# Will this change to a Trainium2 kernel pass its check?

The kernel runs 3 model parts in a row (pe, gru, lumina) on the 8 cores of one Trainium2 chip. It is written with Tile and Bass and kept as a source tree under src/, which a build step joins into one file. The check builds it, runs it in the instruction-level simulator with the race detector on, and compares the outputs with a reference. The source before the change passes.

## The change

~~~diff
--- a/src/gru/layer.py
+++ b/src/gru/layer.py
@@ -1,6 +1,7 @@
 from src.common import tables
 from src.common.lines import Batch
-from src.gru import load, output, steps
+from src.gru import load, output, state, steps
+from src.gru.config import KC
 def prefetch(k):
     up = k.up_done
     for items, mark in ((load.input_weights(k), up[0]), (load.recurrent_weights(k), up[3]), (load.output_weights(k), up[5])):
@@ -12,9 +13,18 @@
         k.pool.after(line, mark)
     load.small(k, batch)
     return batch
-def run(k, y, small, between=()):
-    sb = k.sb
-    g = steps.run(k, y, small, between)
+class Entry:
+    def __init__(self, k, small):
+        self.k, self.g, self.small, self.spread = k, steps.Steps(), small, None
+    def chunk(self, c, mark):
+        if c == 0:
+            steps.first_state(self.k, self.g, self.small)
+        if c < KC:
+            self.spread = state.spread_input(self.k, c, mark)
+        self.last = mark
+def run(k, entry, between=()):
+    sb, g = k.sb, entry.g
+    steps.run(k, g, entry.spread, entry.last, between)
     tables.use(k, tables.ATTENTION)
     late = output.rows(k, g, 4, 2, 0, [(k.dve, g.mul_n[5])], sb.g_y1[:, 1])
     return g, late, lambda: output.rows(k, g, 0, 4, 2, [(k.act, g.sig_z[5])], sb.g_y1[:, 0])
--- a/src/gru/state.py
+++ b/src/gru/state.py
@@ -1,14 +1,12 @@
 from src.common.names import P
 from src.gru.config import EACH, FIRST_BLOCK, KC, SEQ, STEPS
 BANK_A, BANK_B = 5, 6
-def spread_input(k, y):
-    nc, sb = k.nc, k.sb
-    k.dve.after(k.dve, y[KC - 1])
-    for c in range(KC):
-        src = sb.pe_y0[:, c, SEQ * FIRST_BLOCK : SEQ * (FIRST_BLOCK + STEPS)].rearrange("p (s b) -> p s b", b=SEQ)
-        dst = sb.g_xT[:, c].rearrange("p s (two b) -> p s two b", two=2)
-        inst = nc.vector.tensor_copy(dst, src.unsqueeze(2).broadcast_to([P, STEPS, 2, SEQ]))
-    return k.dve.mark(inst)
+def spread_input(k, c, mark):
+    sb = k.sb
+    src = sb.pe_y0[:, c, SEQ * FIRST_BLOCK : SEQ * (FIRST_BLOCK + STEPS)].rearrange("p (s b) -> p s b", b=SEQ)
+    dst = sb.g_xT[:, c].rearrange("p s (two b) -> p s two b", two=2)
+    k.dve.after(k.dve, mark)
+    return k.dve.mark(k.nc.vector.tensor_copy(dst, src.unsqueeze(2).broadcast_to([P, STEPS, 2, SEQ])))
 def compact(k, g, s):
     k.dve.after(k.act, g.heads[s + 1])
     k.dve.after(k.dve, g.tails[s + 1])
--- a/src/gru/steps.py
+++ b/src/gru/steps.py
@@ -21,12 +21,14 @@
             rhs = by_gate[:, cols, EACH * j : EACH * (j + 1)]
             inst = nc.tensor.matmul(out[32 * j : 32 * j + 32, 0:n], lhsT=k.sb.k_ones[0:1, 0:32], rhs=rhs, start=False, stop=True, skip_group_check=True)
     return k.pe.mark(inst)
-def input_part(k, g, s):
-    sb, x = k.sb, k.sb.g_xT[:, :, s]
+def input_r(k, g, s):
+    sb = k.sb
     k.pe.after(k.dve, g.mul_n.get(s - 2))
-    products(k, x, sb.g_w_in, "r", sb.bank(BANKS_A[s % 2]), True, sb.g_b_in[:, :])
+    products(k, sb.g_xT[:, :, s], sb.g_w_in, "r", sb.bank(BANKS_A[s % 2]), True, sb.g_b_in[:, :])
+def input_zn(k, g, s):
+    sb = k.sb
     k.pe.after(k.act, g.sig_z.get(s - 2))
-    return products(k, x, sb.g_w_in, "z n", sb.bank(BANKS_B[s % 2]), True, sb.g_b_in[:, :])
+    return products(k, sb.g_xT[:, :, s], sb.g_w_in, "z n", sb.bank(BANKS_B[s % 2]), True, sb.g_b_in[:, :])
 def keep_xn(k, g, s, mark):
     sb = k.sb
     k.act.after(k.pe, mark)
@@ -63,30 +65,31 @@
     g.new[s] = k.dve.mark(k.nc.vector.tensor_add(sb.g_h[:, (s + 1) % 2], sb.g_n[:, :], sb.g_u[:, :]))
     k.act.after(k.dve, g.new[s])
     k.dve.after(k.dve, g.new[s])
-def run(k, y, small, between):
-    nc, sb = k.nc, k.sb
-    g = Steps()
+def first_state(k, g, small):
     small.done(k.dve)
     small.done(k.pe)
-    first = k.dve.mark(nc.vector.tensor_copy(sb.g_h[:, 0], sb.g_hb[:, :]))
-    g.turned[0], g.heads[0], g.tails[0] = state.turn(k, 0, [(k.dve, y[7])])
-    spread = state.spread_input(k, y)
+    first = k.dve.mark(k.nc.vector.tensor_copy(k.sb.g_h[:, 0], k.sb.g_hb[:, :]))
+    g.turned[0], g.heads[0], g.tails[0] = state.turn(k, 0, [])
+    k.dve.after(k.dve, first)
+def run(k, g, spread, y_last, between):
     for i in range(2):
         k.stream.wait(k.pe, f"g_w_in{i}")
     k.pe.after(k.dve, spread)
-    k.dve.after(k.dve, first)
-    keep_xn(k, g, 0, input_part(k, g, 0))
+    k.pe.after(k.dve, y_last)
+    input_r(k, g, 0)
+    keep_xn(k, g, 0, input_zn(k, g, 0))
     for i in range(8):
         k.stream.wait(k.pe, f"g_w_back{i}")
     for s in range(STEPS):
         ready = gates(k, g, s, state_part(k, g, s))
         if s + 1 < STEPS:
-            mark = input_part(k, g, s + 1)
+            mark = input_zn(k, g, s + 1)
         if s < len(between):
             between[s]()
         g.turned[s + 1], g.heads[s + 1], g.tails[s + 1] = state.turn(k, s + 1, [(k.dve, ready)])
         keep_state(k, g, s)
         if s + 1 < STEPS:
+            input_r(k, g, s + 1)
             keep_xn(k, g, s + 1, mark)
         g.compact[s] = state.compact(k, g, s)
     return g
--- a/src/lumina/attention.py
+++ b/src/lumina/attention.py
@@ -10,7 +10,7 @@
     for h in range(HEADS):
         ps = sb.bank(BANKS_MAX[h])
         for t in range(TILES):
-            inst = nc.tensor.matmul(ps[:, t * TOKENS : (t + 1) * TOKENS], lhsT=sb.l_qa[0:64, h, t * P : (t + 1) * P], rhs=sb.l_ka[0:64, h], start=True, stop=True)
+            inst = nc.tensor.matmul(ps[:, t * TOKENS : (t + 1) * TOKENS], lhsT=sb.l_qa[:, h, t * P : (t + 1) * P], rhs=sb.l_ka[:, h], start=True, stop=True)
         k.dve.after(k.pe, k.pe.mark(inst))
         maxima[h] = k.dve.mark(nc.vector.reduce_max(out=sb.l_m2[:, 2 * h : 2 * h + 2], in_=ps.rearrange("p (t n) -> p t n", t=TILES), axis=AXIS.X))
     ring = softmax.Pass(BANK_ROWS)
@@ -20,7 +20,7 @@
         ps = sb.bank(BANKS_SCORE[h])
         k.pe.after(k.act, rows[h])
         for t in range(TILES):
-            inst = nc.tensor.matmul(ps[:, t * TOKENS : (t + 1) * TOKENS], lhsT=sb.l_ka[0:65, h, t * P : (t + 1) * P], rhs=sb.l_qa[0:65, h], start=True, stop=True)
+            inst = nc.tensor.matmul(ps[:, t * TOKENS : (t + 1) * TOKENS], lhsT=sb.l_ka[:, h, t * P : (t + 1) * P], rhs=sb.l_qa[:, h], start=True, stop=True)
         k.act.after(k.pe, k.pe.mark(inst))
         probs[h] = k.act.mark(nc.scalar.activation(out=sb.l_PT[:, h].rearrange("p t n -> p (t n)"), in_=ps, func=ACT.Exp, scale=SCALE))
     for h in range(HEADS):
--- a/src/lumina/enter.py
+++ b/src/lumina/enter.py
@@ -3,7 +3,7 @@
 from src.common.names import ALU, P
 from src.lumina import load, mod
 from src.lumina.config import EPS, KC, SHIFT_A, XC
-BANK_X, BANK_N, BANKS_ANGLES = 5, 6, (0, 1)
+BANK_X, BANK_N, BANKS_ANGLES = 5, 6, (4, 7)
 def turn(k, rows, mark, bank, out, copier):
     ps = k.sb.bank_bf(bank)[:, 0 : XC * 32]
     k.pe.after(*mark)
@@ -33,15 +33,21 @@
     k.pool.after(k.dve, turn(k, sb.l_n[0:32, :], (k.dve, n), BANK_N, sb.l_nT[:, :, :], k.dve))
     k.x.gather("nall", sb.l_nall[:, :, :, :].rearrange("p r c t -> p r (c t)"), sb.l_nT[:, :, :].rearrange("p c t -> p (c t)"), (k.pool, "mod"))
     return x
-def prepare(k):
-    nc, sb = k.nc, k.sb
+def load_angles(k):
     batch = Batch(k.tc, "l_angles")
+    k.pool.after(k.pe, k.down_done)
     load.angles(k, batch)
-    nc.vector.memset(sb.l_va[:, :, :, :], 1.0)
-    ones = k.dve.mark(nc.vector.memset(sb.l_ka[64:65, :, :], 1.0))
+    return batch
+def tables(k, batch):
+    sb = k.sb
     batch.done(k.pool)
     jobs = [(sb.l_angn[:, i], out[:, :].rearrange("p (c s b) -> p s c b", s=2, b=16)) for i, out in enumerate((sb.l_cosT, sb.l_sinT))]
-    return rope.tables(k, jobs, sb.l_angx, BANKS_ANGLES), ones
+    return rope.tables(k, jobs, sb.l_angx, BANKS_ANGLES)
+def blank(k):
+    nc, sb = k.nc, k.sb
+    nc.vector.memset(sb.l_qa[64:128, :, :], 0.0)
+    nc.vector.memset(sb.l_ka[64:128, :, :], 1.0)
+    return k.dve.mark(nc.vector.memset(sb.l_va[:, :, :, :], 1.0))
 def spread(k, gains):
     nc, sb = k.nc, k.sb
     k.x.arrived(k.dve, "nall")
--- a/src/lumina/layer.py
+++ b/src/lumina/layer.py
@@ -10,18 +10,21 @@
     def __init__(self, k):
         self.k, self.mark = k, None
         self.silu = mod.condition(k)
+        self.batch, self.angles = enter.load_angles(k), None
     def part(self, first, count):
         self.mark = mod.columns(self.k, self.silu, first, count)
         if first + count == 9:
             mod.send(self.k, self.mark)
-    def calls(self):
-        return [lambda: None, lambda: None] + [lambda i=i: self.part(3 * i, 3) for i in range(3)]
-def run(k, g, late, early, y1):
+    def turn_angles(self):
+        self.angles = enter.tables(self.k, self.batch)
+    def calls(self, first):
+        return [first, self.turn_angles] + [lambda i=i: self.part(3 * i, 3) for i in range(3)]
+def run(k, g, late, early, angles, y1):
     sb = k.sb
     x = enter.norm_and_send(k, g, late)
     y1.send(k, 64, 32, sb.g_y1[0:32, 1], (k.act, late))
     y1.send(k, 0, 64, sb.g_y1[0:64, 0], (k.act, early()))
-    angles, ones = enter.prepare(k)
+    ones = enter.blank(k)
     h = enter.spread(k, mod.gains(k))
     turns, v = project.run(k, h, angles, ones)
     mixed = attention.run(k, turns, v)
--- a/src/lumina/plan.py
+++ b/src/lumina/plan.py
@@ -20,10 +20,10 @@
     ("l_nT", L0 + 1536, (P, 6, 32), BF, "l_in", "l_in"),
     ("l_nall", L0 + 2304, (P, 8, 6, 32), BF, "gru_out", "l_in"),
     ("l_xT", L1, (P, 6, 32), BF, "l_in", "l_wo"),
-    ("l_angn", L1 + 384, (P, 2, 2, 32), BF, "l_in", "l_in"),
-    ("l_angx", L0 + 5376, (P, 8, 2, 32, 2), BF, "l_in", "l_in"),
-    ("l_cosT", L1 + 640, (P, 256), BF, "l_in", "l_qkv"),
-    ("l_sinT", L1 + 1152, (P, 256), BF, "l_in", "l_qkv"),
+    ("l_angx", W0 + 84480, (P, 8, 2, 32, 2), BF, "gru", "gru"),
+    ("l_angn", W0 + 86528, (P, 2, 2, 32), BF, "gru", "gru"),
+    ("l_cosT", W0 + 86784, (P, 256), BF, "gru", "l_qkv"),
+    ("l_sinT", W0 + 87296, (P, 256), BF, "gru", "l_qkv"),
     ("l_recv", V0, (P, 8, 384), BF, "l_in", "l_down"),
     ("l_h2all", V0 + 6144, (P, 8, 12, 32), BF, "l_in", "l_ff"),
     ("l_hT", V0 + 12288, (P, 12, 256), BF, "l_in", "l_qkv"),
--- a/src/pe/attention.py
+++ b/src/pe/attention.py
@@ -63,6 +63,7 @@
         for which in range(2):
             k.pe.after(p.turns[i, which].adder, p.turns[i, which].done)
     k.pe.after(k.dve, p.values[last])
+    k.pe.after(k.pool, p.blank)
     tables.use(k, tables.ATTENTION)
     for unit in max_units(k, s, 0):
         unit()
--- a/src/pe/first.py
+++ b/src/pe/first.py
@@ -4,23 +4,22 @@
 LAST = {3: 0, 7: 1, 9: 2}
 def blank(k):
     nc, sb = k.nc, k.sb
-    nc.vector.memset(sb.pe_va[:, :, 64:192], 1.0)
-    nc.vector.memset(sb.pe_qa[64:128, :, :], 0.0)
-    m = k.dve.mark(nc.vector.memset(sb.pe_ka[64:128, :, :], 0.0))
-    k.dve.after(k.dve, m)
-    return k.dve.mark(nc.vector.memset(sb.pe_ka[64:65, :, :], 1.0))
+    k.pool.chain(nc.gpsimd.memset(sb.pe_va[:, :, 64:192], 1.0))
+    k.pool.chain(nc.gpsimd.memset(sb.pe_qa[64:128, :, :], 0.0))
+    return k.pool.chain(nc.gpsimd.memset(sb.pe_ka[64:128, :, :], 1.0))
 def run(k, loads):
     sb = k.sb
     n, p = norm.Norm(), project.Chunks()
-    blank(k)
     loads.consts.done(k.pe)
+    loads.angles.done(k.pool)
+    jobs = [(sb.pe_angn[:, i, c[0] : c[0] + c[1]], columns(out, c)) for c in CHUNKS for i, out in enumerate((sb.pe_cosT, sb.pe_sinT))]
+    tables = rope.tables(k, jobs, sb.pe_angx, (4, 5))
     norm.stats(k, n, 0, loads.x[0])
     norm.rows(k, n, 0)
     norm.stats(k, n, 1, loads.x[1])
     norm.rows(k, n, 1)
     norm.scale(k, n, 0)
     norm.turn(k, n, 0, (0, 1))
-    scaled, bias = project.fold(k, loads.qkv, loads.early)
     marks = {}
     for t in range(2, TILES + 4):
         if t < TILES:
@@ -30,9 +29,7 @@
             norm.scale(k, n, t - 1)
             norm.turn(k, n, t - 1, (0, 1))
         if t == 3:
-            loads.angles.done(k.pool)
-            jobs = [(sb.pe_angn[:, i, c[0] : c[0] + c[1]], columns(out, c)) for c in CHUNKS for i, out in enumerate((sb.pe_cosT, sb.pe_sinT))]
-            tables = rope.tables(k, jobs, sb.pe_angx, (4, 5))
+            scaled, bias = project.fold(k, loads.qkv, loads.early)
         i = LAST.get(t - 3)
         if i is not None:
             project.turn(k, p, i, CHUNKS[i], tables, k.dve if i == 2 else k.pool)
@@ -41,6 +38,6 @@
         if i is not None:
             marks[i] = project.products(k, p, i, CHUNKS[i], [(k.act, n.copied[t - 1]), (k.dve, scaled)])
             project.raw(k, p, i, CHUNKS[i][3], marks[i])
-    k.norms = n
+    k.norms, p.blank = n, blank(k)
     return p
 
--- a/src/pe/layer.py
+++ b/src/pe/layer.py
@@ -12,12 +12,12 @@
         self.x = [Batch(tc, f"x{t}") for t in range(TILES)]
 def start(k):
     loads = Loads(k)
+    load.angles(k, loads.angles)
+    consts.load(k, loads.consts)
     load.x_tiles(k, loads.x)
+    vectors.load_early(k, loads.early)
+    load.projection_weights(k, loads.qkv)
     vectors.load_late(k, loads.late)
-    consts.load(k, loads.consts)
-    load.projection_weights(k, loads.qkv)
-    vectors.load_early(k, loads.early)
-    load.angles(k, loads.angles)
     return loads
 def run(k):
     nc, sb = k.nc, k.sb
@@ -38,9 +38,10 @@
     tables.use(k, tables.GELU)
     act, x2_mark = mlp.up(k, h2)
     tables.use(k, tables.GATES)
+    for line in (k.act, k.dve):
+        k.x.departed(line, k.x.sent)
     gru_layer.prefetch(k)
     lumina_layer.prefetch_early(k)
-    small = gru_layer.small_loads(k, [(k.pe, k.wo_done)])
-    y = mlp.down(k, act, x2_mark)
-    return y, mlp.rows(k, y), small
+    entry = gru_layer.Entry(k, gru_layer.small_loads(k, [(k.pe, k.wo_done)]))
+    return mlp.down(k, act, x2_mark, entry.chunk), entry
 
--- a/src/pe/mlp.py
+++ b/src/pe/mlp.py
@@ -23,7 +23,7 @@
     bias = sb.v_bdls[:, :].unsqueeze(2).broadcast_to([P, KC, OWN])
     k.dve.after(k.dve, ready)
     return act, k.dve.mark(nc.vector.tensor_tensor(out=sb.pe_x2[:, :, :], in0=sb.pe_x2[:, :, :], in1=bias, op=ALU.add))
-def down(k, act, x2_mark):
+def down(k, act, x2_mark, follow):
     nc, sb = k.nc, k.sb
     y = {}
     for m in range(KC):
@@ -42,6 +42,7 @@
         y[m] = k.dve.mark(
             nc.vector.scalar_tensor_tensor(out=sb.pe_y0[:, m], in0=ps, scalar=vectors.col(k, "pe_ls_m", m), in1=sb.pe_x2[:, m], op0=ALU.mult, op1=ALU.add)
         )
+        follow(m, y[m])
     k.down_done = k.pe.n
     return y
 def rows(k, y):
@@ -52,9 +53,8 @@
         nc.tensor.transpose(a[:, m * P : (m + 1) * P], sb.pe_y0[:, m, 0:P], sb.k_ident[:, :])
         inst = nc.tensor.transpose(b[:, m * P : (m + 1) * P], sb.pe_y0[:, m, P:OWN], sb.k_ident[:, :])
     turned = k.pe.mark(inst)
-    for line in (k.act, k.dve):
-        line.after(k.pe, turned)
-        k.x.departed(line, k.x.sent)
+    k.act.after(k.pe, turned)
+    k.dve.after(k.pe, turned)
     wide = k.act.mark(nc.scalar.copy(sb.pe_y0n[:, 0], a))
     return wide, k.dve.mark(nc.vector.tensor_copy(sb.pe_y0n[0:32, 1], b))
 
--- a/src/schedule.py
+++ b/src/schedule.py
@@ -2,18 +2,20 @@
 from src.gru import layer as gru
 from src.lumina import layer as lumina
 from src.pe import layer as pe
+from src.pe import mlp
 def run(k):
     sb = k.sb
     y0, y1, y2 = Rows(k, "y0", 160, 1024), Rows(k, "y1", 96, 768), Rows(k, "y2", 32, 1536)
-    with k.tc.tile_critical(name="pe"):
-        y, (wide, narrow), small = pe.run(k)
-        y0.send(k, 0, 128, sb.pe_y0n[:, 0], (k.act, wide))
-        y0.send(k, 128, 32, sb.pe_y0n[0:32, 1], (k.dve, narrow))
-    with k.tc.tile_critical(name="gru_lumina"):
+    with k.tc.tile_critical(name="trunk"):
+        y, entry = pe.run(k)
         lumina.prefetch_late(k)
         beside = lumina.Beside(k)
-        g, late, early = gru.run(k, y, small, beside.calls())
-        rows = lumina.run(k, g, late, early, y1)
+        def rows_of_y0():
+            wide, narrow = mlp.rows(k, y)
+            y0.send(k, 0, 128, sb.pe_y0n[:, 0], (k.act, wide))
+            y0.send(k, 128, 32, sb.pe_y0n[0:32, 1], (k.dve, narrow))
+        g, late, early = gru.run(k, entry, beside.calls(rows_of_y0))
+        rows = lumina.run(k, g, late, early, beside.angles, y1)
         y2.send(k, 0, 32, sb.l_yn[:, :], (k.act, rows))
         k.x.departed(k.pool, k.x.sent)
         for out in (y0, y1, y2):
~~~

## Review

The diff moves mlp.rows out of the pe section into the GRU's between calls and makes mlp.down call follow(m, y[m]) inside its loop. This look at src/pe/mlp.py asks which PSUM banks, marks and waits down and rows use, since both may now run beside GRU code.

~~~text
$ cat -n src/pe/mlp.py | sed -n '1,62p'
1	from src.common import vectors
2	from src.common.names import ACT, ALU, P
3	from src.pe.config import HIDDEN, KC, OWN
4	from src.pe.plan import DN_HEAD
5	HC = HIDDEN // P
6	BANKS = (0, 1, 2, 3, 6, 7, 4, 5)
7	BANKS_ROWS = (6, 7)
8	def up(k, ready):
9	    nc, sb = k.nc, k.sb
10	    act = {}
11	    k.pe.after(k.dve, ready)
12	    for j in range(HC):
13	        ps = sb.bank(BANKS[j % 8])[:, 0:OWN]
14	        if j % 4 == 0:
15	            k.stream.wait(k.pe, f"w_up{j // 4}")
16	        k.pe.after(k.act, act.get(j - 8))
17	        for c in range(KC):
18	            inst = nc.tensor.matmul(ps, lhsT=sb.w_up[:, j // 4, c, (j % 4) * P : (j % 4 + 1) * P], rhs=sb.pe_h2[:, c], start=(c == 0), stop=(c == KC - 1))
19	        k.act.after(k.pe, k.pe.mark(inst))
20	        act[j] = k.act.mark(nc.scalar.activation(out=sb.pe_hid[:, j], in_=ps, func=ACT.Gelu_apprx_tanh, bias=vectors.col(k, "pe_b_up", j), scale=1.0))
21	        if j % 4 == 3:
22	            k.up_done[j // 4] = k.pe.n
23	    bias = sb.v_bdls[:, :].unsqueeze(2).broadcast_to([P, KC, OWN])
24	    k.dve.after(k.dve, ready)
25	    return act, k.dve.mark(nc.vector.tensor_tensor(out=sb.pe_x2[:, :, :], in0=sb.pe_x2[:, :, :], in1=bias, op=ALU.add))
26	def down(k, act, x2_mark):
27	    nc, sb = k.nc, k.sb
28	    y = {}
29	    for m in range(KC):
30	        ps = sb.bank(BANKS[m % 4])[:, 0:OWN]
31	        k.pe.after(k.act, act[24 + m % 4])
32	        k.pe.after(k.dve, y.get(m - 4))
33	        for j in range(HC):
34	            if m == 0:
35	                k.pe.after(k.act, act[j])
36	                if j % 4 == 0:
37	                    k.stream.wait(k.pe, f"w_dn{j // 4}")
38	            w = sb.w_dn[:, j] if j < DN_HEAD else sb.w_dn_tail[:, j - DN_HEAD]
39	            inst = nc.tensor.matmul(ps, lhsT=w[:, m * P : (m + 1) * P], rhs=sb.pe_hid[:, j], start=(j == 0), stop=(j == HC - 1))
40	        k.dve.after(k.pe, k.pe.mark(inst))
41	        k.dve.after(k.dve, x2_mark)
42	        y[m] = k.dve.mark(
43	            nc.vector.scalar_tensor_tensor(out=sb.pe_y0[:, m], in0=ps, scalar=vectors.col(k, "pe_ls_m", m), in1=sb.pe_x2[:, m], op0=ALU.mult, op1=ALU.add)
44	        )
45	    k.down_done = k.pe.n
46	    return y
47	def rows(k, y):
48	    nc, sb = k.nc, k.sb
49	    a, b = sb.bank_bf(BANKS_ROWS[0]), sb.bank_bf(BANKS_ROWS[1])[0:32]
50	    for m in range(KC):
51	        k.pe.after(k.dve, y[m])
52	        nc.tensor.transpose(a[:, m * P : (m + 1) * P], sb.pe_y0[:, m, 0:P], sb.k_ident[:, :])
53	        inst = nc.tensor.transpose(b[:, m * P : (m + 1) * P], sb.pe_y0[:, m, P:OWN], sb.k_ident[:, :])
54	    turned = k.pe.mark(inst)
55	    for line in (k.act, k.dve):
56	        line.after(k.pe, turned)
57	        k.x.departed(line, k.x.sent)
58	    wide = k.act.mark(nc.scalar.copy(sb.pe_y0n[:, 0], a))
59	    return wide, k.dve.mark(nc.vector.tensor_copy(sb.pe_y0n[0:32, 1], b))
~~~

Lines 6-7, 30 and 47-59 answer: down accumulates in banks 0 to 3, rows transposes into banks 6 and 7 and PE waits there for y[m] and nothing else. The diff shows BANK_B as 6 in src/gru/state.py. Which banks does state.turn write, and with which waits before and after?

~~~text
$ cat -n src/gru/state.py | sed -n '1,60p'
1	from src.common.names import P
2	from src.gru.config import EACH, FIRST_BLOCK, KC, SEQ, STEPS
3	BANK_A, BANK_B = 5, 6
4	def spread_input(k, y):
5	    nc, sb = k.nc, k.sb
6	    k.dve.after(k.dve, y[KC - 1])
7	    for c in range(KC):
8	        src = sb.pe_y0[:, c, SEQ * FIRST_BLOCK : SEQ * (FIRST_BLOCK + STEPS)].rearrange("p (s b) -> p s b", b=SEQ)
9	        dst = sb.g_xT[:, c].rearrange("p s (two b) -> p s two b", two=2)
10	        inst = nc.vector.tensor_copy(dst, src.unsqueeze(2).broadcast_to([P, STEPS, 2, SEQ]))
11	    return k.dve.mark(inst)
12	def compact(k, g, s):
13	    k.dve.after(k.act, g.heads[s + 1])
14	    k.dve.after(k.dve, g.tails[s + 1])
15	    return k.dve.mark(k.nc.vector.tensor_copy(k.sb.g_hC[:, :, s], k.sb.g_hT[:, :, s + 1, 0:SEQ]))
16	def turn(k, s, ready):
17	    nc, sb = k.nc, k.sb
18	    a, b = sb.bank_bf(BANK_A)[:, 0:P], sb.bank_bf(BANK_B)[:, 0:P]
19	    for line, mark in ready:
20	        k.pe.after(line, mark)
21	    first = k.pe.mark(nc.tensor.transpose(a, sb.g_hb[:, 0:P], sb.k_ident[:, :]))
22	    nc.tensor.transpose(b[0:64], sb.g_hb[:, P:EACH], sb.k_ident[:, :])
23	    second = k.pe.mark(nc.tensor.transpose(b[64:128], sb.g_hb[:, P:EACH], sb.k_ident[:, :]))
24	    k.act.after(k.pe, first)
25	    head = k.act.mark(nc.scalar.copy(sb.g_hT[:, 0:4, s], a.rearrange("p (j b) -> p j b", b=32)))
26	    tail = b.rearrange("p (pair odd b) -> p pair odd b", odd=2, b=32)
27	    k.dve.after(k.pe, second)
28	    nc.vector.tensor_copy(sb.g_hT[0:64, 4:6, s], tail[0:64, :, 0])
29	    return second, head, k.dve.mark(nc.vector.tensor_copy(sb.g_hT[64:128, 4:6, s], tail[64:128, :, 1]))
~~~

The diff calls between[0], now rows_of_y0, from src/gru/steps.py after input_zn and before state.turn(s + 1), and moves input_r behind keep_state. Which banks do gates, products and keep_xn use, and what does each engine wait for around that point?

~~~text
$ cat -n src/gru/steps.py | sed -n '1,80p'
1	from src.common.names import ACT, ALU
2	from src.gru import state
3	from src.gru.config import EACH, GROUPS, KC, STEPS
4	BANKS_A, BANKS_B = (0, 1), (2, 3)
5	GATES = {"r": slice(0, 1), "z": slice(1, 2), "r n": slice(0, 3, 2), "z n": slice(1, 3)}
6	class Steps:
7	    def __init__(self):
8	        self.sig_z, self.mul_n, self.copied, self.turned, self.heads, self.tails = {}, {}, {}, {}, {}, {}
9	        self.new, self.compact = {}, {}
10	def products(k, lhs, w, gates, out, start, bias=None):
11	    nc, cols = k.nc, GATES[gates]
12	    n = EACH * len(range(3)[cols])
13	    for c in range(KC):
14	        by_gate = w[:, c].rearrange("p (g n) -> p g n", g=3)
15	        for j in range(GROUPS):
16	            rhs = by_gate[:, cols, EACH * j : EACH * (j + 1)]
17	            inst = nc.tensor.matmul(out[32 * j : 32 * j + 32, 0:n], lhsT=lhs[:, c], rhs=rhs, start=start and c == 0, stop=c == KC - 1, skip_group_check=True)
18	    if bias is not None:
19	        by_gate = bias.rearrange("p (g n) -> p g n", g=3)
20	        for j in range(GROUPS):
21	            rhs = by_gate[:, cols, EACH * j : EACH * (j + 1)]
22	            inst = nc.tensor.matmul(out[32 * j : 32 * j + 32, 0:n], lhsT=k.sb.k_ones[0:1, 0:32], rhs=rhs, start=False, stop=True, skip_group_check=True)
23	    return k.pe.mark(inst)
24	def input_part(k, g, s):
25	    sb, x = k.sb, k.sb.g_xT[:, :, s]
26	    k.pe.after(k.dve, g.mul_n.get(s - 2))
27	    products(k, x, sb.g_w_in, "r", sb.bank(BANKS_A[s % 2]), True, sb.g_b_in[:, :])
28	    k.pe.after(k.act, g.sig_z.get(s - 2))
29	    return products(k, x, sb.g_w_in, "z n", sb.bank(BANKS_B[s % 2]), True, sb.g_b_in[:, :])
30	def keep_xn(k, g, s, mark):
31	    sb = k.sb
32	    k.act.after(k.pe, mark)
33	    k.act.after(k.dve, g.new.get(s - 2))
34	    g.copied[s] = k.act.mark(k.nc.scalar.copy(sb.g_xn[:, s % 2], sb.bank(BANKS_B[s % 2])[:, EACH : 2 * EACH]))
35	def state_part(k, g, s):
36	    sb, h = k.sb, k.sb.g_hT[:, :, s]
37	    k.pe.after(k.act, g.heads[s])
38	    k.pe.after(k.dve, g.tails[s])
39	    first = products(k, h, sb.g_w_back, "r n", sb.bank(BANKS_A[s % 2]), False)
40	    k.pe.after(k.act, g.copied[s])
41	    return first, products(k, h, sb.g_w_back, "z", sb.bank(BANKS_B[s % 2]), False)
42	def gates(k, g, s, marks):
43	    nc, sb = k.nc, k.sb
44	    a, b = sb.bank(BANKS_A[s % 2]), sb.bank(BANKS_B[s % 2])
45	    old = sb.g_h[:, s % 2]
46	    k.act.after(k.pe, marks[0])
47	    sig_r = k.act.mark(nc.scalar.activation(out=sb.g_r[:, :], in_=a[:, 0:EACH], func=ACT.Sigmoid))
48	    k.act.after(k.pe, marks[1])
49	    k.act.after(k.dve, g.new.get(s - 1))
50	    g.sig_z[s] = k.act.mark(nc.scalar.activation(out=sb.g_z[:, :], in_=b[:, 0:EACH], func=ACT.Sigmoid))
51	    k.dve.after(k.act, sig_r)
52	    g.mul_n[s] = k.dve.chain(nc.vector.tensor_mul(sb.g_t[:, :], sb.g_r[:, :], a[:, EACH : 2 * EACH]))
53	    k.act.after(k.dve, k.dve.mark(nc.vector.tensor_add(sb.g_t[:, :], sb.g_t[:, :], sb.g_xn[:, s % 2])))
54	    tanh = k.act.mark(nc.scalar.activation(out=sb.g_n[:, :], in_=sb.g_t[:, :], func=ACT.Tanh))
55	    k.dve.after(k.act, tanh)
56	    k.dve.chain(nc.vector.tensor_sub(sb.g_u[:, :], old, sb.g_n[:, :]))
57	    k.dve.after(k.act, g.sig_z[s])
58	    k.dve.chain(nc.vector.tensor_mul(sb.g_u[:, :], sb.g_u[:, :], sb.g_z[:, :]))
59	    k.dve.after(k.pe, g.turned[s])
60	    return k.dve.mark(nc.vector.tensor_add(sb.g_hb[:, :], sb.g_n[:, :], sb.g_u[:, :]))
61	def keep_state(k, g, s):
62	    sb = k.sb
63	    g.new[s] = k.dve.mark(k.nc.vector.tensor_add(sb.g_h[:, (s + 1) % 2], sb.g_n[:, :], sb.g_u[:, :]))
64	    k.act.after(k.dve, g.new[s])
65	    k.dve.after(k.dve, g.new[s])
66	def run(k, y, small, between):
67	    nc, sb = k.nc, k.sb
68	    g = Steps()
69	    small.done(k.dve)
70	    small.done(k.pe)
71	    first = k.dve.mark(nc.vector.tensor_copy(sb.g_h[:, 0], sb.g_hb[:, :]))
72	    g.turned[0], g.heads[0], g.tails[0] = state.turn(k, 0, [(k.dve, y[7])])
73	    spread = state.spread_input(k, y)
74	    for i in range(2):
75	        k.stream.wait(k.pe, f"g_w_in{i}")
76	    k.pe.after(k.dve, spread)
77	    k.dve.after(k.dve, first)
78	    keep_xn(k, g, 0, input_part(k, g, 0))
79	    for i in range(8):
80	        k.stream.wait(k.pe, f"g_w_back{i}")
~~~

state.py lines 18-23 show PE writing bank 6 with only the ready marks, and steps.py line 60 returns a DVE mark. mlp.py line 58 has ACT reading bank 6. Hazard named: turn(1) may overwrite bank 6 under that copy. Which waits do after, mark and chain in src/common/lines.py, imported in the diff, really issue?

~~~text
$ cat -n src/common/lines.py | sed -n '1,75p'
1	class Line:
2	    def __init__(self, tc, engine, name):
3	        self.e, self.name = engine, name
4	        self.sem = tc.alloc_semaphore(f"line_{name}")
5	        self.n = 0
6	        self.seen = {}
7	    def mark(self, inst):
8	        inst.then_inc(self.sem, 1)
9	        self.n += 1
10	        return self.n
11	    def chain(self, inst):
12	        value = self.mark(inst)
13	        self.after(self, value)
14	        return value
15	    def after(self, line, value):
16	        if value and self.seen.get(line.name, 0) < value:
17	            self.e.wait_ge(line.sem, value)
18	            self.seen[line.name] = value
19	class Batch:
20	    def __init__(self, tc, name):
21	        self.name, self.sem, self.n = name, tc.alloc_semaphore(f"batch_{name}"), 0
22	    def load(self, engine, out, in_):
23	        engine.dma_start(out=out, in_=in_).then_inc(self.sem, 16)
24	        self.n += 16
25	        return self
26	    def done(self, line):
27	        if line.seen.get(self.name, 0) < self.n:
28	            line.e.wait_ge(self.sem, self.n)
29	            line.seen[self.name] = self.n
~~~

The diff runs y0.send inside between[0] and moves departed ahead of gru_layer.prefetch. This look asks where send, departed, bank, bank_bf, tile_critical and the Rows class stand, to learn whether any of them makes PE wait for the ACT copy of mlp.py line 58.

~~~text
$ grep -rnE 'def (send|departed|bank|bank_bf|arrived|gather|tables|use)\b|class Rows|tile_critical|BANK[A-Z_]* *=|BANK[A-Z_]*, ' src
src/pe/output.py:4:BANKS = (0, 1, 2, 3)
src/pe/output.py:5:BANKS_NORM = (4, 5)
src/pe/output.py:47:        sb.k_eps[:, 0:1], BANKS_NORM, sb.pe_h2[:, :, :], lambda i: vectors.col(k, "pe_g_m", i), lambda i: vectors.col(k, "pe_b_m", i),
src/pe/mlp.py:6:BANKS = (0, 1, 2, 3, 6, 7, 4, 5)
src/pe/mlp.py:7:BANKS_ROWS = (6, 7)
src/pe/project.py:4:BANK_Q, BANK_K, BANKS_TURN, BANKS_V = 2, 3, (4, 5), (6, 7)
src/pe/project.py:38:    for which, bank in enumerate((BANK_Q, BANK_K)):
src/pe/project.py:53:    for which, bank in enumerate((BANK_Q, BANK_K)):
src/pe/attention.py:5:BANKS_MAX, BANKS_SCORE, BANKS_OUT = (0, 2), (4, 5), (6, 7)
src/gru/state.py:3:BANK_A, BANK_B = 5, 6
src/gru/steps.py:4:BANKS_A, BANKS_B = (0, 1), (2, 3)
src/schedule.py:8:    with k.tc.tile_critical(name="pe"):
src/schedule.py:12:    with k.tc.tile_critical(name="gru_lumina"):
src/common/arena.py:3:BANK = 512
src/common/arena.py:26:    def bank(self, first, count=1):
src/common/arena.py:28:    def bank_bf(self, first, count=1):
src/common/tables.py:5:def use(k, name):
src/common/results.py:2:class Rows:
src/common/results.py:6:    def send(self, k, at, n, src, ready):
src/common/results.py:11:    def arrived(self, k, line):
src/common/consts.py:11:def tables():
src/common/rope.py:2:def tables(k, jobs, wide, banks):
src/common/exchange.py:6:    def send(self, key, dst, src, behind=None, **pattern):
src/common/exchange.py:14:    def gather(self, key, dst, src, behind=None):
src/common/exchange.py:18:    def arrived(self, line, key):
src/common/exchange.py:23:    def departed(self, line, sent):
src/lumina/output.py:5:BANKS, BANK_SUM, BANKS_NORM = (0, 1, 2, 6), 7, (3, 4)
src/lumina/output.py:22:    att, mark = reduce.total(k, "att", BANK_SUM, [])
src/lumina/output.py:34:        KC, OWN, WIDTH, sb.k_eps[:, 1:2], BANKS_NORM, sb.l_h2[:, :, :], lambda i: sb.l_g2[:, i : i + 1], lambda i: mod.vector(k, SHIFT_M, i),
src/lumina/mlp.py:4:BANKS_GATE, BANKS_UP, BANKS_DOWN, BANK_SUM, BANK_ROWS = (0, 2), (1, 6), (3, 4, 5, 7), 0, 1
src/lumina/mlp.py:40:    ff, mark = reduce.total(k, "ff", BANK_SUM, [])
src/lumina/mlp.py:46:    ps = sb.bank_bf(BANK_ROWS, 2)[0:32]
src/lumina/project.py:4:BANKS_MEAN, BANKS_V = (3, 4, 5), (6, 7)
src/lumina/mod.py:4:BANK = 7
src/lumina/mod.py:24:def send(k, mark):
src/lumina/enter.py:6:BANK_X, BANK_N, BANKS_ANGLES = 5, 6, (0, 1)
src/lumina/enter.py:32:    x = turn(k, y, (k.act, rows_mark), BANK_X, sb.l_xT[:, :, :], k.act)
src/lumina/enter.py:33:    k.pool.after(k.dve, turn(k, sb.l_n[0:32, :], (k.dve, n), BANK_N, sb.l_nT[:, :, :], k.dve))
src/lumina/attention.py:4:BANKS_MAX, BANK_ROWS, BANKS_SCORE, BANKS_OUT = (3, 4, 5), (6, 7), (0, 1, 2), (3, 4, 5)
~~~

lines.py lines 15-18 show after waits only on the line and value it is given. So turn(1) waits for the DVE mark alone unless a call between makes PE wait. The last result placed Rows.send in src/common/results.py; does it, or its ready argument, make PE wait for wide?

~~~text
$ cat -n src/common/results.py | sed -n '1,30p'
1	from src.common.names import BF, CORES
2	class Rows:
3	    def __init__(self, k, name, rows, width):
4	        self.name, self.pieces = name, []
5	        self.buf = k.nc.dram_tensor(f"rows_{name}", [CORES, rows, width], BF)
6	    def send(self, k, at, n, src, ready):
7	        key = f"{self.name}_{at}"
8	        k.pool.after(*ready)
9	        k.x.send(key, self.buf[:, at : at + n, :], src, repeat="R p f -> S R p f")
10	        self.pieces.append(key)
11	    def arrived(self, k, line):
12	        for key in self.pieces:
13	            k.x.arrived(line, key)
14	        line.e.clobber_nop([line.e.lower_ap(self.buf[:, :, :])])
15	    def store(self, k, out, blocks, first):
16	        n = CORES * 16
17	        dst = out[first * n : (first + blocks) * n, :].rearrange("(i c b) d -> c i (b d)", c=CORES, b=16)
18	        src = self.buf[:, 16 * first : 16 * (first + blocks), :].rearrange("c (i b) d -> c i (b d)", b=16)
19	        k.nc.sync.dma_start(out=dst, in_=src)
~~~

The same grep lists bank and bank_bf in src/common/arena.py at lines 26 and 28, and BANK = 512. This look asks whether banks 6 of the two functions are the same bytes, so that the ACT copy in mlp.py line 58 and the transposes in state.py lines 22-23 truly overlap.

~~~text
$ cat -n src/common/arena.py | sed -n '1,45p'
1	from src.common.names import BF, F32, P
2	FIRST, END = 16512, 229344
3	BANK = 512
4	STAGES = ("start", "qkv", "att", "wo", "up", "down", "gru", "gru_out", "l_in", "l_qkv", "l_att", "l_wo", "l_ff", "l_down", "end")
5	WIDTH = {BF: 2, F32: 4}
6	def row_bytes(shape, dtype):
7	    n = WIDTH[dtype]
8	    for d in shape[1:]:
9	        n *= d
10	    return n
11	def clash(a, b):
12	    (_, at_a, shape_a, type_a, from_a, to_a), (_, at_b, shape_b, type_b, from_b, to_b) = a, b
13	    bytes_meet = at_a < at_b + row_bytes(shape_b, type_b) and at_b < at_a + row_bytes(shape_a, type_a)
14	    stage = STAGES.index
15	    return bytes_meet and stage(from_a) <= stage(to_b) and stage(from_b) <= stage(to_a)
16	class Arena:
17	    def __init__(self, nc, rows):
18	        self.rows = list(rows)
19	        for i, a in enumerate(self.rows):
20	            assert a[1] % 32 == 0 and FIRST + a[1] + row_bytes(a[2], a[3]) <= END, a
21	            for b in self.rows[:i]:
22	                assert not clash(a, b), (a, b)
23	        for name, at, shape, dtype, _, _ in self.rows:
24	            setattr(self, name, nc.alloc_sbuf_tensor_at(name, list(shape), dtype, offset=FIRST + at))
25	        self._psum = nc.alloc_psum_tensor("psum_banks", [P, 8 * BANK], F32)
26	    def bank(self, first, count=1):
27	        return self._psum[:, first * BANK : (first + count) * BANK]
28	    def bank_bf(self, first, count=1):
29	        return self.bank(first, count).bitcast(BF)
~~~

The diff moves departed(line, k.x.sent) for ACT and DVE from mlp.rows to before gru_layer.prefetch, and the grep put it in src/common/exchange.py line 23. Which semaphore does that wait test?

~~~text
$ cat -n src/common/exchange.py | sed -n '1,40p'
1	class Exchange:
2	    def __init__(self, tc, nc):
3	        self.tc, self.nc = tc, nc
4	        self.left, self.sent = tc.alloc_semaphore("exchange_left"), 0
5	        self.came = {}
6	    def send(self, key, dst, src, behind=None, **pattern):
7	        if behind:
8	            self.arrived(*behind)
9	        sem = self.tc.alloc_semaphore(f"came_{key}")
10	        self.nc.gpsimd.remote_dma_broadcast_einops(dst, src, sem, self.left, **pattern)
11	        self.sent += self.nc.gpsimd.remote_dma_broadcast_local_sem_inc
12	        self.came[key] = (sem, 16)
13	        return self.sent
14	    def gather(self, key, dst, src, behind=None):
15	        return self.send(key, dst, src, behind, repeat="R p f -> S p R f")
16	    def scatter(self, key, dst, src, behind=None):
17	        return self.send(key, dst, src, behind, rearrange="R p S f -> S p R f")
18	    def arrived(self, line, key):
19	        sem, value = self.came[key]
20	        if line.seen.get(key, 0) < value:
21	            line.e.wait_ge(sem, value)
22	            line.seen[key] = value
23	    def departed(self, line, sent):
24	        if line.seen.get("left", 0) < sent:
25	            line.e.wait_ge(self.left, sent)
26	            line.seen["left"] = sent
~~~

Rows.send makes the pool wait for wide, and departed tests exchange_left on ACT and DVE; neither makes PE wait, and both bank functions address the same bytes. Next hazard, from the plan hunk: which tiles lie at W0 or span down, gru and gru_out, and until which stage do pe_y0n and l_qa live?

~~~text
$ grep -rnE '^    \(".*("down"|"gru"|"gru_out"|W0 |pe_y0|l_qa|l_ka|l_va)|^[A-Z]+[0-9]?(, [A-Z0-9]+)* = [0-9(A-Z]' src
src/main.py:10:EIGHT = ("core_a", "core_b", "hbm")
src/pe/config.py:2:TOKENS, WIDTH, HIDDEN = 1280, 1024, 4096
src/pe/config.py:3:KC = WIDTH // P
src/pe/config.py:4:HEAD = 64
src/pe/config.py:5:TILES = TOKENS // P
src/pe/config.py:6:OWN = TOKENS // CORES
src/pe/config.py:7:SLOTS = 16
src/pe/config.py:8:EPS = 1e-5
src/pe/config.py:9:SCALE = 0.125
src/pe/config.py:10:CHUNKS = ((0, 4, 0, 512, 64, 0), (4, 4, 512, 512, 64, 64), (8, 2, 1024, 256, 32, 128))
src/pe/output.py:4:BANKS = (0, 1, 2, 3)
src/pe/mlp.py:5:HC = HIDDEN // P
src/pe/mlp.py:6:BANKS = (0, 1, 2, 3, 6, 7, 4, 5)
src/pe/plan.py:5:ROWS = (
src/pe/plan.py:9:    ("w_dn", W_DN, (P, DN_HEAD, 1024), BF, "start", "down"),
src/pe/plan.py:10:    ("w_dn_tail", W_DN + DN_HEAD * 2048, (P, 32 - DN_HEAD, 1024), BF, "att", "down"),
src/pe/plan.py:36:    ("pe_x2", A0, (P, 8, 160), F32, "wo", "down"),
src/pe/plan.py:42:    ("pe_hid", A0 + 29184, (P, 32, 160), BF, "up", "down"),
src/pe/plan.py:43:    ("pe_y0", A0 + 19200, (P, 8, 160), BF, "down", "gru_out"),
src/pe/plan.py:44:    ("pe_y0n", A0 + 21760, (P, 2, 1024), BF, "down", "gru"),
src/pe/attention.py:4:PIECES = ((0, 640), (640, 640))
src/gru/config.py:1:STEPS, SEQ, UNITS = 6, 16, 768
src/gru/config.py:2:GROUPS, EACH = 4, 192
src/gru/config.py:3:KC = 6
src/gru/plan.py:3:W0 = 4096
src/gru/plan.py:4:G0 = A0 + 29184 + 10240
src/gru/plan.py:5:ROWS = (
src/gru/plan.py:6:    ("g_w_in", W0, (P, 6, 2304), BF, "down", "gru"),
src/gru/plan.py:7:    ("g_w_back", W0 + 27648, (P, 6, 2304), BF, "down", "gru"),
src/gru/plan.py:8:    ("g_w_o", W0 + 55296, (P, 6, 768), BF, "down", "gru_out"),
src/gru/plan.py:9:    ("g_h", G0, (P, 2, 192), F32, "down", "gru"),
src/gru/plan.py:10:    ("g_hb", G0 + 1536, (P, 192), BF, "down", "gru"),
src/gru/plan.py:11:    ("g_hT", G0 + 1920, (P, 6, 7, 32), BF, "down", "gru_out"),
src/gru/plan.py:12:    ("g_xT", G0 + 4608, (P, 6, 6, 32), BF, "down", "gru_out"),
src/gru/plan.py:13:    ("g_b_in", G0 + 6912, (1, 2304), BF, "down", "gru"),
src/gru/plan.py:14:    ("g_b_o", G0 + 11520, (1, 768), BF, "down", "gru_out"),
src/gru/plan.py:15:    ("g_r", A0 + 25856, (P, 192), F32, "gru", "gru"),
src/gru/plan.py:16:    ("g_z", A0 + 26624, (P, 192), F32, "gru", "gru"),
src/gru/plan.py:17:    ("g_xn", A0 + 34688, (P, 2, 192), F32, "gru", "gru"),
src/gru/plan.py:18:    ("g_u", A0 + 28160, (P, 192), F32, "gru", "gru"),
(85 lines in all)
~~~

The grep of definitions put tables in src/common/rope.py line 2, and the diff now calls it from between[1] with banks 4 and 7. Which engines write and read those banks, and which waits stand before its first PE write, given that DVE reads bank 7 in mlp.py line 59?

~~~text
$ cat -n src/common/rope.py | sed -n '1,40p'
1	from src.common.names import ALU, P
2	def tables(k, jobs, wide, banks):
3	    nc, sb = k.nc, k.sb
4	    turned, copied = {}, {}
5	    for g, (angles, out) in enumerate(jobs):
6	        n, slot = angles.shape[1], 4 * (g % 2)
7	        k.pool.after(k.pe, turned.get(g - 2))
8	        for h in range(2):
9	            src = angles.unsqueeze(3).broadcast_to([P, n, 32, 2])
10	            spread = k.pool.mark(nc.gpsimd.tensor_copy(wide[:, slot : slot + n, h], src))
11	        ps = sb.bank_bf(banks[g % 2])
12	        k.pe.after(k.pool, spread)
13	        k.pe.after(k.act, copied.get(g - 2))
14	        for t in range(n):
15	            src = wide[:, slot + t].rearrange("p h i two -> p (h i two)")
16	            inst = nc.tensor.transpose(ps[:, t * P : (t + 1) * P], src, sb.k_ident[:, :])
17	        turned[g] = k.pe.mark(inst)
18	        k.act.after(k.pe, turned[g])
19	        copied[g] = k.act.mark(nc.scalar.copy(out, ps[:, 0 : n * P].rearrange("p (t c b) -> p t c b", c=8, b=16)))
20	    return copied[len(jobs) - 1]
21	class Turn:
22	    cos = sin = done = turned = None
23	def rotate(k, raw, raw_mark, n, cos, sin, bank, bank_free, t1, t2, before, outs, adder):
24	    nc, sb, r = k.nc, k.sb, Turn()
25	    r.adder = adder
26	    ps = sb.bank(bank)[:, 0:n]
27	    for line in (k.pe, k.pool):
28	        line.after(*raw_mark)
29	    k.pe.after(*bank_free)
30	    r.turned = k.pe.mark(nc.tensor.matmul(ps, lhsT=sb.k_turn[:, :], rhs=raw, start=True, stop=True))
31	    if before:
32	        k.pool.after(before.adder, before.done)
33	        k.dve.after(before.adder, before.done)
34	    r.cos = k.pool.mark(nc.gpsimd.tensor_mul(t1, raw, cos))
35	    k.dve.after(k.pe, r.turned)
36	    r.sin = k.dve.mark(nc.vector.tensor_mul(t2, ps, sin))
37	    adder.after(k.pool, r.cos)
38	    adder.after(k.dve, r.sin)
39	    for rows, dst in outs:
40	        inst = adder.e.tensor_tensor(out=dst, in0=t1[rows], in1=t2[rows], op=ALU.add)
~~~

rope.tables writes banks with PE waits on the pool and earlier copies alone; state_part(1) waiting for tails[1], after narrow on DVE, closes bank 7. The plan keeps pe_y0n from down to gru; the cut listing did not show l_qa. Does the race detector described in the docs cover PSUM reads by ACT against PE writes?

~~~text
$ grep -rnE '[Rr]ace (detector|check)|race.*(PSUM|psum)|(PSUM|psum).*race|tile_critical' docs
(library or docs, not printed)
~~~

With one critical section named trunk, waits that stood between pe and gru_lumina may be lost for the prefetches and for l_angx, l_qa and l_va. This look asks which of src/lumina's lines wait on down_done, and where those tiles lie and until when.

~~~text
$ grep -rnE 'down_done|prefetch_late|l_qa"|l_ka"|l_va"|l_angx"|^[A-Z]+0, |[A-Z][01] = |"gru"' src/lumina
src/lumina/layer.py:6:def prefetch_late(k):
src/lumina/layer.py:8:        k.stream.push(key, out, in_, [(k.pe, k.down_done)])
src/lumina/plan.py:3:W0 = 68608
src/lumina/plan.py:4:V0 = 4096
src/lumina/plan.py:5:L0, L1 = A0, A0 + 29184 + 18048
src/lumina/plan.py:9:    ("l_w_mod", W0 + 19968, (P, 12, 1152), BF, "gru", "gru"),
src/lumina/plan.py:10:    ("l_w_gate", W0 + 47616, (P, 12, 512), BF, "gru", "l_ff"),
src/lumina/plan.py:11:    ("l_w_up", W0 + 59904, (P, 12, 512), BF, "gru", "l_ff"),
src/lumina/plan.py:12:    ("l_w_down", W0 + 72192, (P, 4, 1536), BF, "gru", "l_down"),
src/lumina/plan.py:13:    ("l_silu", 3264, (P, 12), BF, "start", "gru"),
src/lumina/plan.py:14:    ("l_modown", 3296, (P, 9), F32, "start", "gru"),
src/lumina/plan.py:18:    ("l_th", 3776, (P, 12), F32, "start", "gru"),
src/lumina/plan.py:24:    ("l_angx", L0 + 5376, (P, 8, 2, 32, 2), BF, "l_in", "l_in"),
src/lumina/plan.py:36:    ("l_qa", V0 + 30720, (P, 3, 256), BF, "l_in", "l_att"),
src/lumina/plan.py:37:    ("l_ka", V0 + 32256, (P, 3, 256), BF, "l_in", "l_att"),
src/lumina/plan.py:38:    ("l_va", V0 + 33792, (P, 2, 3, 128), BF, "l_in", "l_att"),
~~~

The psum page says unordered accesses by two engines to one bank and quadrant are reported, and the Tile page says that inside the body of a critical section Tile puts no waits of its own between one instruction and another. The lumina grep shows prefetch_late waiting for down_done; l_qa lies from 34816, inside g_w_back, and the order of its memset stays unread. Does the ACT copy against turn(1) in bank 6 decide the check?

## Verdict

1. The change merges both critical sections and runs mlp.rows as between[0], after gates(0) and input_zn(1), directly before state.turn(1). Formerly rows preceded the section boundary and the GRU.
2. Bank 6, decisive: mlp.py lines 49-54 transpose into banks 6 and 7; line 58 lets ACT copy bank 6. state.py lines 18-23 then let PE write bank 6 again, columns 0 to 127, inside the copied range. Its wait is ready, the DVE mark of steps.py line 60, issued in gates(0) before the copy. lines.py lines 15-18 wait only on the named line. Rows.send (results.py line 8) makes the pool wait for wide, not PE. The next PE wait on ACT, heads[1] in state_part(1), follows the writes. Nothing orders copy and overwrite.
3. Earlier bank 6 readers: down waits for act[j] for each j (mlp.py lines 33-35), and state_part(0) waits for tails[0] before rows. Closed.
4. Bank 7: narrow precedes tails[1] on DVE, and state_part(1) waits for tails[1] before rope.tables runs at step 1. Closed.
5. l_angx at 68608+84480=153088 starts where l_w_down ends, 68608+72192+12288. The diff's load_angles waits for down_done. pe_y0n ends at A0+25856, where g_r begins. Closed.
6. Open, weighed lower: the pool's pe blanks, the l_qa memset over g_w_back, the earlier departed waits. The outcome is likely a race report on bank 6.

Forecast: data race.

## The check

~~~text
tile_stack_pe_gru_lumina.py: 42 modules, 1589 lines
E   concourse.bass_interp.WorkerRaceCondition: Worker process crashed during simulation: 1 (exit code 1), 2 (exit code 1), 3 (exit code 1), 4 (exit code 1), 5 (exit code 1), 6 (exit code 1), 7 (exit code 1), 8 (exit code 1)
E   Worker 1 raised bass_rust.PsumBankConflict: PSUM bank conflict (core 0): Activation READ(psum_banks) and the earlier DVE READ(psum_banks) both use PSUM bank 6, partitions 0-31, and nothing orders them: the earlier instruction is DVE instruction #169 and engine Activation is only synchronized with DVE instructions through #164. Two engines may not access one 2048-byte PSUM bank within the same 32-partition quadrant at the same time, reads included and whether or not their bytes overlap (here partitions 0-63 on DVE and 0-127 on Activation): the bank is one single-ported RAM per partition and the hardware does not arbitrate. On trn2 the NEFF runs to completion and NRT reports TRAINIUM_NC_ERROR_TYPE_PSUM_COLLISION (NRT_EXEC_COMPLETED_WITH_ERR, code 1004), a colliding read can return corrupted data and a colliding Activation or DVE write is mostly dropped; measured for every pairing of a PE write, an Activation read or write and a DVE read or write in one block, clean across quadrants and across banks. Order the two with a semaphore wait, or put them on different banks. (neuron-cc's s
E   Prior Instruction I-2607 : DVE TensorCopy wait:S[line_pe]>=262 out=[dt.bfloat16@timed_kernel/g_hT_160_set+928:[[1344, 64], [224, 2], [1, 32]]] in=[dt.bfloat16@psum_banks_set+6144:[[8192, 64], [64, 2], [1, 32]]]  layer=timed_kernel
E   Current Instruction I-2594 : ACT TensorCopy wait:S[line_pe]>=260 out=[dt.bfloat16@timed_kernel/pe_y0n_154_set:[[2048, 128], [1, 1024]]] in=[dt.bfloat16@psum_banks_set+6144:[[8192, 128], [1, 1024]]]  update:S[line_act]++1 layer=timed_kernel
E   Prior READ AP: PhysicalAccessPattern(ap=[[8192, 64], [64, 2], [1, 32]], offset=6144, dtype=dt.bfloat16, dynamic_ap_info=None, memref='psum_banks', memsetref='psum_banks_set', shape_register=None, bass_ap=None)
E   Current READ AP: PhysicalAccessPattern(ap=[[8192, 128], [1, 1024]], offset=6144, dtype=dt.bfloat16, dynamic_ap_info=None, memref='psum_banks', memsetref='psum_banks_set', shape_register=None, bass_ap=None)
E   Prior Instruction Traceback:
E     File "test_sim_stack_pe_gru_lumina.py", line 1161, in test_tile_stack_pe_gru_lumina
E       _rtest()
E     File "test_sim_stack_pe_gru_lumina.py", line 867, in test_tile_stack_pe_gru_lumina
E       _ret = tile_stack_pe_gru_lumina_kernel(tc, ins, outs)
E     File "src/main.py:35, in tile_stack_pe_gru_lumina_kernel
E       schedule__run(k)
E     File "src/schedule.py:17, in schedule__run
E       g, late, early = gru_layer__run(k, entry, beside.calls(rows_of_y0))
E     File "src/gru/layer.py:27, in gru_layer__run
E       gru_steps__run(k, g, entry.spread, entry.last, between)
E     File "src/gru/steps.py:89, in gru_steps__run
E       g.turned[s + 1], g.heads[s + 1], g.tails[s + 1] = gru_state__turn(k, s + 1, [(k.dve, ready)])
E     File "src/gru/state.py:26, in gru_state__turn
E       nc.vector.tensor_copy(sb.g_hT[0:64, 4:6, s], tail[0:64, :, 0])
E   Current Instruction Traceback:
E     File "test_sim_stack_pe_gru_lumina.py", line 1161, in test_tile_stack_pe_gru_lumina
E       _rtest()
E     File "test_sim_stack_pe_gru_lumina.py", line 867, in test_tile_stack_pe_gru_lumina
E       _ret = tile_stack_pe_gru_lumina_kernel(tc, ins, outs)
E     File "src/main.py:35, in tile_stack_pe_gru_lumina_kernel
E       schedule__run(k)
E     File "src/schedule.py:17, in schedule__run
E       g, late, early = gru_layer__run(k, entry, beside.calls(rows_of_y0))
E     File "src/gru/layer.py:27, in gru_layer__run
E       gru_steps__run(k, g, entry.spread, entry.last, between)
E     File "src/gru/steps.py:88, in gru_steps__run
E       between[s]()
E     File "src/schedule.py:14, in rows_of_y0
E       wide, narrow = pe_mlp__rows(k, y)
E     File "src/pe/mlp.py:58, in pe_mlp__rows
E       wide = k.act.mark(nc.scalar.copy(sb.pe_y0n[:, 0], a))
E   (The other workers' errors are in this exception's `raised`, and on stderr.)
1 failed
~~~

## Finding the cause

The check answers the question: ACT's copy at mlp.py line 58 and DVE's tail copy at state.py line 26 share bank 6 unordered. Moving rows from bank 6 to bank 4 is one candidate. Which bank, engines and waits do condition and columns in src/lumina/mod.py use, with BANK = 7 there?

~~~text
$ cat -n src/lumina/mod.py | sed -n '1,50p'
1	from src.common import vectors
2	from src.common.names import ACT, ALU, P
3	from src.lumina.config import GAIN_A, GAIN_M, KC
4	BANK = 7
5	def vector(k, which, c=0, count=1):
6	    at = KC * which + c
7	    return k.sb.l_mod[:, :, :].rearrange("p r j -> p (r j)")[:, at : at + count]
8	def condition(k):
9	    nc, sb = k.nc, k.sb
10	    cond = vectors.col(k, "lumina_cond", 0, KC)
11	    k.dve.after(k.act, k.act.mark(nc.scalar.activation(out=sb.l_th[:, :], in_=cond, func=ACT.Tanh, scale=0.5)))
12	    k.dve.chain(nc.vector.scalar_tensor_tensor(out=sb.l_th[:, :], in0=sb.l_th[:, :], scalar=1.0, in1=cond, op0=ALU.add, op1=ALU.mult))
13	    return k.dve.mark(nc.vector.tensor_scalar_mul(sb.l_silu[:, :], sb.l_th[:, :], 0.5))
14	def columns(k, silu, first, count):
15	    nc, sb = k.nc, k.sb
16	    ps = sb.bank(BANK)
17	    k.pe.after(k.dve, silu)
18	    for j in range(first, first + count):
19	        if j % 3 == 0:
20	            k.stream.wait(k.pe, f"l_mod{j // 3}")
21	        for c in range(KC):
22	            inst = nc.tensor.matmul(ps[:, j : j + 1], lhsT=sb.l_w_mod[:, c, j * P : (j + 1) * P], rhs=sb.l_silu[:, c : c + 1], start=(c == 0), stop=(c == KC - 1))
23	    return k.pe.mark(inst)
24	def send(k, mark):
25	    nc, sb = k.nc, k.sb
26	    k.dve.after(k.pe, mark)
27	    k.pool.after(k.dve, k.dve.mark(nc.vector.tensor_add(sb.l_modown[:, :], sb.bank(BANK)[:, 0:9], vectors.col(k, "lumina_b_mod", 0, 9))))
28	    k.x.gather("mod", sb.l_mod[:, :, :], sb.l_modown[:, :])
29	def gains(k):
30	    nc, sb = k.nc, k.sb
31	    k.x.arrived(k.dve, "mod")
32	    nc.vector.tensor_scalar_add(sb.l_g1[:, :], vector(k, GAIN_A, 0, KC), 1.0)
33	    return k.dve.mark(nc.vector.tensor_scalar_add(sb.l_g2[:, :], vector(k, GAIN_M, 0, KC), 1.0))
~~~

The earlier grep listed bank constants and several definitions. This look asks which lines of src/gru address a PSUM bank, to see whether bank 4 or bank 7 has any user between mlp.up and the tables call of step 1.

~~~text
$ grep -rnE 'bank(_bf)?\(|BANKS?_?[A-Z]*\b|output\.rows' src/gru
src/gru/output.py:6:    ps = sb.bank(bank, 2)[0:n]
src/gru/layer.py:29:    late = output.rows(k, g, 4, 2, 0, [(k.dve, g.mul_n[5])], sb.g_y1[:, 1])
src/gru/layer.py:30:    return g, late, lambda: output.rows(k, g, 0, 4, 2, [(k.act, g.sig_z[5])], sb.g_y1[:, 0])
src/gru/state.py:3:BANK_A, BANK_B = 5, 6
src/gru/state.py:16:    a, b = sb.bank_bf(BANK_A)[:, 0:P], sb.bank_bf(BANK_B)[:, 0:P]
src/gru/steps.py:4:BANKS_A, BANKS_B = (0, 1), (2, 3)
src/gru/steps.py:27:    products(k, sb.g_xT[:, :, s], sb.g_w_in, "r", sb.bank(BANKS_A[s % 2]), True, sb.g_b_in[:, :])
src/gru/steps.py:31:    return products(k, sb.g_xT[:, :, s], sb.g_w_in, "z n", sb.bank(BANKS_B[s % 2]), True, sb.g_b_in[:, :])
src/gru/steps.py:36:    g.copied[s] = k.act.mark(k.nc.scalar.copy(sb.g_xn[:, s % 2], sb.bank(BANKS_B[s % 2])[:, EACH : 2 * EACH]))
src/gru/steps.py:41:    first = products(k, h, sb.g_w_back, "r n", sb.bank(BANKS_A[s % 2]), False)
src/gru/steps.py:43:    return first, products(k, h, sb.g_w_back, "z", sb.bank(BANKS_B[s % 2]), False)
src/gru/steps.py:46:    a, b = sb.bank(BANKS_A[s % 2]), sb.bank(BANKS_B[s % 2])
~~~

The diff moves BANKS_ANGLES to 4 and 7 in src/lumina/enter.py and puts the tables call in between[1]. This look asks how the changed enter.py orders load_angles, tables, blank and norm_and_send, since any of them may share banks or bytes with rows after a move to bank 4.

~~~text
$ cat -n src/lumina/enter.py | sed -n '1,70p'
1	from src.common import consts, rope
2	from src.common.lines import Batch
3	from src.common.names import ALU, P
4	from src.lumina import load, mod
5	from src.lumina.config import EPS, KC, SHIFT_A, XC
6	BANK_X, BANK_N, BANKS_ANGLES = 5, 6, (4, 7)
7	def turn(k, rows, mark, bank, out, copier):
8	    ps = k.sb.bank_bf(bank)[:, 0 : XC * 32]
9	    k.pe.after(*mark)
10	    for c in range(XC):
11	        inst = k.nc.tensor.transpose(ps[:, c * 32 : (c + 1) * 32], rows[:, c * P : (c + 1) * P], k.sb.k_ident[0:32, 0:32])
12	    copier.after(k.pe, k.pe.mark(inst))
13	    copy = k.nc.scalar.copy if copier is k.act else k.nc.vector.tensor_copy
14	    return copier.mark(copy(out.rearrange("p c t -> p (c t)"), ps))
15	def norm_and_send(k, g, rows_mark):
16	    nc, sb = k.nc, k.sb
17	    y = sb.g_y1[0:32, 1]
18	    k.dve.after(k.act, rows_mark)
19	    for i in range(2):
20	        inst = nc.vector.bn_stats(sb.v_st[0:32, 0, i], y[:, 384 * i : 384 * i + 384])
21	    k.dve.chain(inst)
22	    stats = k.dve.mark(nc.vector.bn_aggr(sb.v_mv[0:32, 0], sb.v_st[0:32, 0].rearrange("p a b -> p (a b)")))
23	    rs = sb.v_rs[0:32, 0:1]
24	    k.pool.after(k.dve, stats)
25	    k.pool.chain(nc.gpsimd.tensor_scalar_add(rs, sb.v_mv[0:32, 0, 1:2], EPS))
26	    root = k.pool.mark(consts.inverse_root(k, rs, 1, 32))
27	    k.dve.after(k.pool, root)
28	    k.dve.after(k.dve, stats)
29	    n = k.dve.mark(nc.vector.tensor_scalar(out=sb.l_n[0:32, :], in0=y, scalar1=sb.v_mv[0:32, 0, 0:1], scalar2=rs, op0=ALU.subtract, op1=ALU.mult))
30	    k.pe.after(k.act, g.heads[6])
31	    k.pe.after(k.dve, g.tails[6])
32	    x = turn(k, y, (k.act, rows_mark), BANK_X, sb.l_xT[:, :, :], k.act)
33	    k.pool.after(k.dve, turn(k, sb.l_n[0:32, :], (k.dve, n), BANK_N, sb.l_nT[:, :, :], k.dve))
34	    k.x.gather("nall", sb.l_nall[:, :, :, :].rearrange("p r c t -> p r (c t)"), sb.l_nT[:, :, :].rearrange("p c t -> p (c t)"), (k.pool, "mod"))
35	    return x
36	def load_angles(k):
37	    batch = Batch(k.tc, "l_angles")
38	    k.pool.after(k.pe, k.down_done)
39	    load.angles(k, batch)
40	    return batch
41	def tables(k, batch):
42	    sb = k.sb
43	    batch.done(k.pool)
44	    jobs = [(sb.l_angn[:, i], out[:, :].rearrange("p (c s b) -> p s c b", s=2, b=16)) for i, out in enumerate((sb.l_cosT, sb.l_sinT))]
45	    return rope.tables(k, jobs, sb.l_angx, BANKS_ANGLES)
46	def blank(k):
47	    nc, sb = k.nc, k.sb
48	    nc.vector.memset(sb.l_qa[64:128, :, :], 0.0)
49	    nc.vector.memset(sb.l_ka[64:128, :, :], 1.0)
50	    return k.dve.mark(nc.vector.memset(sb.l_va[:, :, :, :], 1.0))
51	def spread(k, gains):
52	    nc, sb = k.nc, k.sb
53	    k.x.arrived(k.dve, "nall")
54	    k.dve.after(k.dve, gains)
55	    marks = []
56	    for c in range(KC):
57	        src = sb.l_nall[:, :, c % XC]
58	        dst = sb.l_hT[:, c].rearrange("p (r t) -> p r t", t=32)
59	        marks.append(k.dve.mark(nc.vector.tensor_scalar(out=dst, in0=src, scalar1=sb.l_g1[:, c : c + 1], scalar2=mod.vector(k, SHIFT_A, c), op0=ALU.mult, op1=ALU.add)))
60	    return marks
~~~

The trace left the memsets over the old g_w_back bytes open. This look asks in which order src/lumina/layer.py of the changed kernel runs Beside, norm_and_send, blank and the projections, and which call of Beside comes before rows.

~~~text
$ cat -n src/lumina/layer.py | sed -n '1,45p'
1	from src.common import tables
2	from src.lumina import attention, enter, load, mlp, mod, output, project
3	def prefetch_early(k):
4	    for key, out, in_ in load.projection_weights(k):
5	        k.stream.push(key, out, in_, [(k.pe, k.up_done[7])])
6	def prefetch_late(k):
7	    for key, out, in_ in (*load.mod_weights(k), *load.mlp_weights(k)):
8	        k.stream.push(key, out, in_, [(k.pe, k.down_done)])
9	class Beside:
10	    def __init__(self, k):
11	        self.k, self.mark = k, None
12	        self.silu = mod.condition(k)
13	        self.batch, self.angles = enter.load_angles(k), None
14	    def part(self, first, count):
15	        self.mark = mod.columns(self.k, self.silu, first, count)
16	        if first + count == 9:
17	            mod.send(self.k, self.mark)
18	    def turn_angles(self):
19	        self.angles = enter.tables(self.k, self.batch)
20	    def calls(self, first):
21	        return [first, self.turn_angles] + [lambda i=i: self.part(3 * i, 3) for i in range(3)]
22	def run(k, g, late, early, angles, y1):
23	    sb = k.sb
24	    x = enter.norm_and_send(k, g, late)
25	    y1.send(k, 64, 32, sb.g_y1[0:32, 1], (k.act, late))
26	    y1.send(k, 0, 64, sb.g_y1[0:64, 0], (k.act, early()))
27	    ones = enter.blank(k)
28	    h = enter.spread(k, mod.gains(k))
29	    turns, v = project.run(k, h, angles, ones)
30	    mixed = attention.run(k, turns, v)
31	    x2, sum_mark = output.run(k, mixed, x)
32	    tables.use(k, tables.SILU)
33	    return mlp.run(k, x2, sum_mark, k.x.sent)
~~~

Columns uses bank 7 from step 2 on, rows runs first, and the GRU grep names banks 0 to 3, 5, 6 and output's variable bank; bank 4 does not appear there. The y0 sends now leave later: which lines wait for departure, and could pe_y0n's bytes be overwritten before?

~~~text
$ grep -rnE 'departed\(|x\.sent|\.sent\b|bank_free|BANKS_ROWS' src
src/pe/layer.py:42:        k.x.departed(line, k.x.sent)
src/pe/mlp.py:7:BANKS_ROWS = (6, 7)
src/pe/mlp.py:50:    a, b = sb.bank_bf(BANKS_ROWS[0]), sb.bank_bf(BANKS_ROWS[1])[0:32]
src/schedule.py:20:        k.x.departed(k.pool, k.x.sent)
src/common/rope.py:23:def rotate(k, raw, raw_mark, n, cos, sin, bank, bank_free, t1, t2, before, outs, adder):
src/common/rope.py:29:    k.pe.after(*bank_free)
src/common/exchange.py:4:        self.left, self.sent = tc.alloc_semaphore("exchange_left"), 0
src/common/exchange.py:11:        self.sent += self.nc.gpsimd.remote_dma_broadcast_local_sem_inc
src/common/exchange.py:13:        return self.sent
src/common/exchange.py:23:    def departed(self, line, sent):
src/lumina/reduce.py:6:    k.x.departed(line, free)
src/lumina/output.py:8:    spreads, bank_free = [], {}
src/lumina/layer.py:33:    return mlp.run(k, x2, sum_mark, k.x.sent)
~~~

enter.py line 46 starts blank and layer.py lines 24-27 put it after norm_and_send. The plan rows at L0 decide whether a Lumina tile takes the bytes A0+21760 to A0+25856 of pe_y0n while the sends of y0 may still read them. Which rows of src/lumina/plan.py lie there?

~~~text
$ cat -n src/lumina/plan.py | sed -n '1,62p'
1	from src.common.names import BF, F32, P
2	from src.pe.plan import A0
3	W0 = 68608
4	V0 = 4096
5	L0, L1 = A0, A0 + 29184 + 18048
6	ROWS = (
7	    ("l_w_qkv", W0, (P, 12, 576), BF, "down", "l_qkv"),
8	    ("l_w_o", W0 + 13824, (P, 2, 1536), BF, "down", "l_wo"),
9	    ("l_w_mod", W0 + 19968, (P, 12, 1152), BF, "gru", "gru"),
10	    ("l_w_gate", W0 + 47616, (P, 12, 512), BF, "gru", "l_ff"),
11	    ("l_w_up", W0 + 59904, (P, 12, 512), BF, "gru", "l_ff"),
12	    ("l_w_down", W0 + 72192, (P, 4, 1536), BF, "gru", "l_down"),
13	    ("l_silu", 3264, (P, 12), BF, "start", "gru"),
14	    ("l_modown", 3296, (P, 9), F32, "start", "gru"),
15	    ("l_mod", 3360, (P, 8, 9), F32, "start", "end"),
16	    ("l_g1", 3648, (P, 12), F32, "start", "end"),
17	    ("l_g2", 3712, (P, 12), F32, "start", "end"),
18	    ("l_th", 3776, (P, 12), F32, "start", "gru"),
19	    ("l_n", L0, (P, 768), BF, "l_in", "l_in"),
20	    ("l_nT", L0 + 1536, (P, 6, 32), BF, "l_in", "l_in"),
21	    ("l_nall", L0 + 2304, (P, 8, 6, 32), BF, "gru_out", "l_in"),
22	    ("l_xT", L1, (P, 6, 32), BF, "l_in", "l_wo"),
23	    ("l_angx", W0 + 84480, (P, 8, 2, 32, 2), BF, "gru", "gru"),
24	    ("l_angn", W0 + 86528, (P, 2, 2, 32), BF, "gru", "gru"),
25	    ("l_cosT", W0 + 86784, (P, 256), BF, "gru", "l_qkv"),
26	    ("l_sinT", W0 + 87296, (P, 256), BF, "gru", "l_qkv"),
27	    ("l_recv", V0, (P, 8, 384), BF, "l_in", "l_down"),
28	    ("l_h2all", V0 + 6144, (P, 8, 12, 32), BF, "l_in", "l_ff"),
29	    ("l_hT", V0 + 12288, (P, 12, 256), BF, "l_in", "l_qkv"),
30	    ("l_sq", V0 + 18432, (P, 3, 256), BF, "l_qkv", "l_qkv"),
31	    ("l_rs", V0 + 19968, (P, 3, 256), F32, "l_qkv", "l_qkv"),
32	    ("l_ln", V0 + 23040, (P, 3, 256), F32, "l_qkv", "l_qkv"),
33	    ("l_qg", V0 + 26112, (P, 3, 256), BF, "l_qkv", "l_qkv"),
34	    ("l_t1", V0 + 27648, (P, 3, 256), BF, "l_qkv", "l_qkv"),
35	    ("l_t2", V0 + 29184, (P, 3, 256), BF, "l_qkv", "l_qkv"),
36	    ("l_qa", V0 + 30720, (P, 3, 256), BF, "l_in", "l_att"),
37	    ("l_ka", V0 + 32256, (P, 3, 256), BF, "l_in", "l_att"),
38	    ("l_va", V0 + 33792, (P, 2, 3, 128), BF, "l_in", "l_att"),
39	    ("l_PT", V0 + 35328, (P, 3, 2, 256), BF, "l_att", "l_att"),
40	    ("l_lnr", V0 + 38400, (P, 2, 256), F32, "l_att", "l_att"),
41	    ("l_rl", V0 + 40448, (P, 2, 256), F32, "l_att", "l_att"),
42	    ("l_m2", V0 + 42496, (P, 6), F32, "l_att", "l_att"),
43	    ("l_mix", V0 + 42528, (P, 2, 256), BF, "l_att", "l_wo"),
44	    ("l_send", V0 + 43552, (P, 8, 12, 32), BF, "l_wo", "l_down"),
45	    ("l_x2", V0 + 18432, (P, 12, 32), F32, "l_wo", "l_down"),
46	    ("l_x2b", V0 + 19968, (P, 12, 32), BF, "l_wo", "l_wo"),
47	    ("l_c", V0 + 20736, (P, 12, 32), F32, "l_wo", "l_wo"),
48	    ("l_sq2", V0 + 22272, (P, 12, 32), BF, "l_wo", "l_wo"),
49	    ("l_rstd", V0 + 23040, (P, 2, 32), F32, "l_wo", "l_wo"),
50	    ("l_h2", V0 + 23296, (P, 12, 32), BF, "l_wo", "l_wo"),
51	    ("l_hid", V0 + 24064, (P, 4, 256), BF, "l_ff", "l_down"),
52	    ("l_sg", V0 + 26112, (P, 2, 256), F32, "l_ff", "l_ff"),
53	    ("l_c2", V0 + 28160, (P, 12, 32), F32, "l_down", "l_down"),
54	    ("l_y", V0 + 29696, (P, 12, 32), BF, "l_down", "end"),
55	    ("l_yn", V0 + 30464, (32, 1536), BF, "l_down", "end"),
56	)
~~~

The Lumina rows printed show no tile on A0+21760 to A0+25856: l_nall ends at A0+2304+3072 and other L0 rows lie lower. The cut listing hid later GRU rows. Does a gru_out tile such as g_y1, read by the y1 sends, lie on pe_y0n's bytes?

~~~text
$ grep -rnE 'A0|G0' src/gru/plan.py
2:from src.pe.plan import A0
4:G0 = A0 + 29184 + 10240
9:    ("g_h", G0, (P, 2, 192), F32, "down", "gru"),
10:    ("g_hb", G0 + 1536, (P, 192), BF, "down", "gru"),
11:    ("g_hT", G0 + 1920, (P, 6, 7, 32), BF, "down", "gru_out"),
12:    ("g_xT", G0 + 4608, (P, 6, 6, 32), BF, "down", "gru_out"),
13:    ("g_b_in", G0 + 6912, (1, 2304), BF, "down", "gru"),
14:    ("g_b_o", G0 + 11520, (1, 768), BF, "down", "gru_out"),
15:    ("g_r", A0 + 25856, (P, 192), F32, "gru", "gru"),
16:    ("g_z", A0 + 26624, (P, 192), F32, "gru", "gru"),
17:    ("g_xn", A0 + 34688, (P, 2, 192), F32, "gru", "gru"),
18:    ("g_u", A0 + 28160, (P, 192), F32, "gru", "gru"),
19:    ("g_t", A0 + 28928, (P, 192), F32, "gru", "gru"),
20:    ("g_n", A0 + 29696, (P, 192), F32, "gru", "gru"),
21:    ("g_hC", A0 + 33536, (P, 6, 6, 16), BF, "gru", "gru_out"),
22:    ("g_y1", A0 + 30464, (P, 2, 768), BF, "gru", "l_in"),
~~~

A move of rows to bank 4 puts one read there by ACT ahead of the tables' PE write of step 1. This look reads the changed loop of src/gru/steps.py: does state_part(1), with its waits for heads[1] and tails[1], still stand before between[1]?

~~~text
$ cat -n src/gru/steps.py | sed -n '66,97p'
66	    k.act.after(k.dve, g.new[s])
67	    k.dve.after(k.dve, g.new[s])
68	def first_state(k, g, small):
69	    small.done(k.dve)
70	    small.done(k.pe)
71	    first = k.dve.mark(k.nc.vector.tensor_copy(k.sb.g_h[:, 0], k.sb.g_hb[:, :]))
72	    g.turned[0], g.heads[0], g.tails[0] = state.turn(k, 0, [])
73	    k.dve.after(k.dve, first)
74	def run(k, g, spread, y_last, between):
75	    for i in range(2):
76	        k.stream.wait(k.pe, f"g_w_in{i}")
77	    k.pe.after(k.dve, spread)
78	    k.pe.after(k.dve, y_last)
79	    input_r(k, g, 0)
80	    keep_xn(k, g, 0, input_zn(k, g, 0))
81	    for i in range(8):
82	        k.stream.wait(k.pe, f"g_w_back{i}")
83	    for s in range(STEPS):
84	        ready = gates(k, g, s, state_part(k, g, s))
85	        if s + 1 < STEPS:
86	            mark = input_zn(k, g, s + 1)
87	        if s < len(between):
88	            between[s]()
89	        g.turned[s + 1], g.heads[s + 1], g.tails[s + 1] = state.turn(k, s + 1, [(k.dve, ready)])
90	        keep_state(k, g, s)
91	        if s + 1 < STEPS:
92	            input_r(k, g, s + 1)
93	            keep_xn(k, g, s + 1, mark)
94	        g.compact[s] = state.compact(k, g, s)
95	    return g
~~~

steps.py lines 84-89 answer that state_part(1), with its waits for heads[1] and tails[1], stands before between[1]. The GRU plan puts no gru_out tile on the bytes of pe_y0n. Does the check pass once rows uses bank 4 instead of bank 6, with its overlap beside the GRU kept?

The message names bank 6, read by ACT at mlp.py line 58 (pe_y0n copy) and by DVE at state.py line 26 (tail copy of turn(1)), with nothing ordering them. schedule.py now runs mlp.rows as between[0], at steps.py line 88, just before state.turn(1) at line 89. BANKS_ROWS is (6, 7) and BANK_B is 6. PE enters turn(1) with only ready, a DVE mark from gates(0) that precedes the copy, so its transposes and the DVE tail copy may run while ACT still reads bank 6. Before the change, rows ended in the earlier critical section. The reuse of bank 6 inside the GRU loop, set off by moving rows_of_y0 into beside.calls, is the cause.

~~~diff
--- a/src/pe/mlp.py
+++ b/src/pe/mlp.py
@@ -4,7 +4,7 @@
 from src.pe.plan import DN_HEAD
 HC = HIDDEN // P
 BANKS = (0, 1, 2, 3, 6, 7, 4, 5)
-BANKS_ROWS = (6, 7)
+BANKS_ROWS = (4, 7)
 def up(k, ready):
     nc, sb = k.nc, k.sb
     act = {}
~~~

Likely passes. PE waited for act[30], the last reader of bank 4, during down. Tables next writes banks 4 and 7 at step 1, after state_part(1) waits for heads[1] and tails[1], which follow both copies. The Lumina memsets and attention, not yet run, are the remaining risk.

~~~text
tile_stack_pe_gru_lumina.py: 42 modules, 1589 lines
Relative error of output 0 in the simulator: 2.944e-03
Relative error of output 1 in the simulator: 3.911e-03
Relative error of output 2 in the simulator: 4.379e-03
1 passed
~~~

## Why

The change runs mlp.rows as between[0], directly before state.turn(1). ACT then copies PSUM bank 6 into pe_y0n (src/pe/mlp.py line 58); in turn(1) PE transposes into that bank and DVE copies its tail to g_hT (src/gru/state.py). PE enters turn(1) behind ready, a DVE mark issued before ACT's copy, and DVE's tail copy waits for PE; neither waits for ACT's copy. Worker 1's PsumBankConflict names the reads by ACT and DVE, not PE's overwrite, which the verdict had named. Changing BANKS_ROWS to (4, 7) alone passed; no run tried an added wait.

In these runs ACT's copy failed where turn(1) reused the rows bank behind an earlier DVE mark, and held where a section boundary (before the change) or PE's wait for heads[1] (after the patch) stood before the bank's next use.

Read before the verdict: src/pe/mlp.py:1-62, src/gru/state.py:1-60, src/gru/steps.py:1-80, src/common/lines.py:1-75, src/common/results.py:1-30, src/common/arena.py:1-45, src/common/exchange.py:1-40, src/common/rope.py:1-40.
